# Will this change to a Trainium2 kernel pass its check?

The kernel runs 3 model parts in a row (loftr, wavlm, wan) on the 8 cores of one Trainium2 chip. It is written with Tile and Bass and kept as a source tree under src/, which a build step joins into one file. The check builds it, runs it in the instruction-level simulator with the race detector on, and compares the outputs with a reference. The source before the change passes.

## The change

~~~diff
--- a/src/schedule.py
+++ b/src/schedule.py
@@ -39,39 +39,37 @@
     with s.block(h, "stream_loftr_o", gate=l["l_got"]):
         loftr_front.later_loads(s, l, ins, ("o", "mup"))
     loftr.queries(h, k, l)
-    with h.section("small_wavlm", [s.late]):
-        wavlm_loads.small_loads(h, s.late, nc.scalar, k, w, ins)
     loftr.prefix(h, k, l)
     exchange.scatter(tc, (l["l_pab"][:, :], l["l_pre"][:, :]), pattern=exchange.ROWS)
     loftr.inside(h, k, l)
     wan.mem_columns(h, k, n)
-    with h.section("small_wan", [s.late]):
-        wan_loads.vector_rows(h, s.late, nc.scalar, k["rows2"], ins)
-    with s.block(h, "stream_wavlm", gate=l["l_pab"]):
+    with s.block(h, "stream_wavlm", gate=l["l_pab"], small=s.late):
         loftr_front.later_loads(s, l, ins, ("mdown",))
+        wavlm_loads.bias_loads(s.late, nc.sync, w, ins)
         wavlm_loads.loads(s, w, ins, ("k", "v", "q"))
+        wavlm_loads.small_loads(h, s.late, nc.sync, k, w, ins)
+        wan_loads.vector_rows(h, s.late, nc.sync, k["rows2"], ins)
         wan_loads.slot_columns(h, s, n, ins)
     loftr.closing(h, k, l, n)
     with s.block(h, "stream_wavlm_o"):
         wavlm_loads.loads(s, w, ins, ("o",))
-    wavlm.vector_table(h, k, w)
-    wan.cond(h, k, n)
     wavlm.project(h, s, k, w, l["l_y"], l["l_y"][:, :, 0:NA])
     exchange.gather(tc, (flat(w["w_kg"]), flat3(w["w_ks"])), (w["w_vg"][:, :, :], w["w_vs"][:, :]))
     loftr.rows_out(h, k, l)
-    wan.keep_warm(h, k, 14)
+    wavlm.vector_table(h, k, w)
+    wan.keep_warm(h, k, 10)
     exchange.quiet_gather(
         tc, n["n_kv2g"][:, :, :, :, :].rearrange("p t a r c -> p (t a) r c"), flat(n["n_kvs2"], "p t a c -> p (t a) c"),
         "R p j c -> S p j R c", w["w_vg"][:, :, :])
-    wavlm.attention(h, s, k, w, l["l_y"], l["l_y"][:, :, 0:NA])
+    wavlm.attention(h, k, w, l["l_y"], l["l_y"][:, :, 0:NA])
     with s.block(h, "stream_mod", gate=w["w_vg"], small=s.late):
         wavlm_loads.ffn_loads(s, w, ins)
         wan_loads.mod_columns(s, n, ins, 0)
         wan_loads.mod_columns(s, n, ins, 1)
         wan_loads.late_small(h, s.late, nc.sync, n, ins)
     exchange.gather(tc, *((flat(w[f"w_xg{c}"]), flat3(w[f"w_nb{c}"])) for c in range(2)))
+    wan.cond(h, k, n)
     wan.modulation(h, k, n)
-    wan.cross_keys(h, k, n)
     exchange.gather(tc, (n["n_modg"][:, :].rearrange("p (r c) -> p r c", r=8), n["n_msend"][:, :]), stream="mod")
     exchange.quiet_gather(tc, y0_all[:, :, :], l["l_ynat"][:, :], "R p f -> S R p f", w["w_xg1"][:, :, :, :])
     with s.block(h, "stream_slots", gate=w["w_xg1"]):
@@ -79,44 +77,48 @@
     wavlm.feed_forward(h, k, w)
     exchange.scatter(tc, *((flat(w[f"w_parts{c}"]), flat(w[f"w_part{c}"])) for c in range(2)))
     wan.spread(h, k, n)
-    wan.fold(h, n, range(0, 6))
+    wan.fold(h, n, range(0, 3))
     wan.keep_warm(h, k, 8)
     with s.block(h, "stream_o", gate=w["w_parts1"]):
-        wan_loads.square(s, n, ins, "o", range(0, 2))
+        wan_loads.square(s, n, ins, "o", range(0, 1))
     wavlm.finish(h, k, w)
     wan.input_norm(h, k, n, w)
     exchange.gather(tc, (flat(n["n_ng"]), flat3(n["n_wn"])))
-    wan.rope_tables(h, k, n)
+    wan.fold(h, n, range(3, 6))
+    wan.keep_warm(h, k, 12)
     with s.block(h, "stream_cq", gate=n["n_ng"]):
-        wan_loads.square(s, n, ins, "cq", range(3, 4))
-        wan_loads.square(s, n, ins, "o", range(2, 3))
-    wan.keep_warm(h, k, 8)
+        wan_loads.square(s, n, ins, "o", range(1, 3))
     wan.queries_keys(h, k, n)
     exchange.gather(tc, (n["n_sg"][:, :], n["n_srow"][:, :]), pattern="R p f -> S (R p) f")
     wan.values_rope(h, k, n)
     wan.keep_warm(h, k, 6, bank=5)
     with s.block(h, "stream_co", gate=n["n_sg"]):
         wan_loads.square(s, n, ins, "o", range(3, 4))
-        wan_loads.square(s, n, ins, "co", range(0, 2))
+        wan_loads.square(s, n, ins, "cq", range(3, 4))
+        wan_loads.square(s, n, ins, "co", range(0, 3))
     wan.self_attention(h, k, n)
     exchange.scatter(tc, (flat(n["n_recv"]), flat(n["n_send"])))
-    wan.keep_warm(h, k, 10)
+    wan.normal_keys(h, k, n)
+    wan.turn_keys(h, k, n)
+    wan.keep_warm(h, k, 3)
     wan.zeros(h, n)
     wavlm.rows_out(h, k, w)
     with s.block(h, "stream_last", gate=n["n_recv"]):
-        wan_loads.square(s, n, ins, "co", range(2, 4))
+        wan_loads.square(s, n, ins, "co", range(3, 4))
     wan.token_stages(h, k, n, w)
     with s.block(h, "stream_ffn"):
         wan_loads.feed_forward(s, n, ins)
     exchange.gather(tc, *((flat(n[f"n_hg{c}"]), flat3(n[f"n_h3{c}"])) for c in range(4)))
     exchange.quiet_gather(tc, y1_all[:, :, :], w["w_ynat"][:, :], "R p f -> S R p f", n["n_hg3"][:, :, :, :])
+    y0 = outs[0]
+    gate = nc.sync.keepalive_nop([nc.sync.lower_ap(n["n_hg3"][:, :, :, :])])
+    with tc.issue_after(gate.ins):
+        nc.sync.dma_start(out=y0[0:512, :].rearrange("(r p) f -> r p f", p=NA), in_=y0_all[:, 0:NA, :])
+        nc.sync.dma_start(out=y0[512:640, :].rearrange("(r p) f -> r p f", p=NB), in_=y0_all[:, NA:, :])
+        nc.sync.dma_start(out=outs[1][:, :].rearrange("(r p) f -> r p f", p=NA), in_=y1_all[:, :, :])
     wan.keep_warm(h, k, 10)
     wan.feed_forward(h, k, n)
     exchange.scatter(tc, *((flat(n[f"n_parts{c}"]), flat(n[f"n_part{c}"])) for c in range(4)))
-    y0 = outs[0]
-    nc.scalar.dma_start(out=y0[0:512, :].rearrange("(r p) f -> r p f", p=NA), in_=y0_all[:, 0:NA, :])
-    nc.scalar.dma_start(out=y0[512:640, :].rearrange("(r p) f -> r p f", p=NB), in_=y0_all[:, NA:, :])
-    nc.scalar.dma_start(out=outs[1][:, :].rearrange("(r p) f -> r p f", p=NA), in_=y1_all[:, :, :])
     wan.finish(h, k, n)
     exchange.gather(tc, (n["n_yall"][:, :, :], n["n_ynat"][:, :]))
     for half in range(2):
--- a/src/wan/crosskv.py
+++ b/src/wan/crosskv.py
@@ -34,29 +34,26 @@
         lane, copy = (act, nc.scalar.copy) if tt else (dve, nc.vector.tensor_copy)
         lane.wait(h.pe, counts[tt])
         lane.holds(t["n_kvs2"], at=lane.up(copy(t["n_kvs2"][:, tt, :, :], bank[:, 0:384].rearrange("p (a c) -> p a c", a=2))))
-def keys(h, k, t, banks):
+def _rows(t, tt):
+    return t["n_kv2g"][:, tt, 0, :, :].rearrange("p r c -> p (r c)")
+def normal_keys(h, k, t):
+    nc, act, dve = h.nc, h.act, h.dve
+    vecs = k["vecs2"]
+    nc.vector.tensor_tensor(t["n_gg"][:, :], vecs[:, G_CQ : G_CQ + 12], vecs[:, G_CK : G_CK + 12], ALU.mult)
+    for tt in range(2):
+        act.then(nc.scalar.activation(t["n_junk"][:, :], _rows(t, tt), ACT.Square, accum_out=t["n_r2"][:, tt : tt + 1]))
+    dve.wait(act, norms.rsqrt(h, t["n_r2"][:, :], t["n_r2"][:, :], 1.0 / D, EPS))
+    for tt in range(2):
+        ins = nc.vector.tensor_scalar(_rows(t, tt), _rows(t, tt), t["n_r2"][:, tt : tt + 1], None, ALU.mult)
+    dve.up(ins)
+def turn_keys(h, k, t, banks):
     nc, pe, act, dve = h.nc, h.pe, h.act, h.dve
-    vecs = k["vecs2"]
-    dve.up(nc.vector.tensor_tensor(t["n_gg"][:, :], vecs[:, G_CQ : G_CQ + 12], vecs[:, G_CK : G_CK + 12], ALU.mult))
-    gains = dve.n
-    for tt in range(2):
-        src = t["n_kv2g"][:, tt, 0, :, :].rearrange("p r c -> p (r c)")
-        act.then(nc.scalar.activation(t["n_junk"][:, :], src, ACT.Square, accum_out=t["n_r2"][:, tt : tt + 1]))
-    scale = norms.rsqrt(h, t["n_r2"][:, :], t["n_r2"][:, :], 1.0 / D, EPS)
-    dve.wait(act, scale)
-    for tt in range(2):
-        src = t["n_kv2g"][:, tt, 0, :, :].rearrange("p r c -> p (r c)")
-        ins = nc.vector.tensor_scalar(src, src, t["n_r2"][:, tt : tt + 1], None, ALU.mult)
-    pe.wait(dve, dve.up(ins))
-    act.wait(dve, gains)
-    free = {}
-    for b in range(3):
-        bank = banks[b]
+    for b, bank in enumerate(banks):
         view = bank[:, :].bitcast(BF16)
         for i in range(4):
             head = b * 4 + i
             for tt in range(2):
-                src = t["n_kv2g"][:, tt, 0, :, :].rearrange("p r c -> p (r c)")[:, head * 128 : head * 128 + 128]
+                src = _rows(t, tt)[:, head * 128 : head * 128 + 128]
                 ins = nc.tensor.transpose(view[:, i * 256 + tt * 128 : i * 256 + tt * 128 + 128], src, k["ident"][:, :])
         turned = pe.up(ins)
         lane = act if b % 2 else dve
--- a/src/wan/layer.py
+++ b/src/wan/layer.py
@@ -26,12 +26,17 @@
         h.pe.holds(*_names(t, "mem", "memT"), k["ident"], *h.bank[0:3])
         h.act.holds(t["n_memT"], h.bank[1])
         h.dve.holds(t["n_memT"], h.bank[0], h.bank[2])
-def cross_keys(h, k, t):
-    with h.section("wan_keys"):
-        crosskv.keys(h, k, t, h.bank[0:3])
+def normal_keys(h, k, t):
+    with h.section("wan_normal_keys"):
+        crosskv.normal_keys(h, k, t)
+        h.act.holds(*_names(t, "kv2g", "junk", "r2"))
+        h.dve.holds(*_names(t, "kv2g", "gg", "r2"), k["vecs2"])
+def turn_keys(h, k, t):
+    with h.section("wan_turn_keys"):
+        crosskv.turn_keys(h, k, t, h.bank[0:3])
         h.pe.holds(t["n_kv2g"], k["ident"], *h.bank[0:3])
-        h.act.holds(*_names(t, "kv2g", "junk", "r2", "gg", "k2T"), *h.bank[0:3])
-        h.dve.holds(*_names(t, "kv2g", "gg", "r2", "k2T"), k["vecs2"], *h.bank[0:3])
+        h.act.holds(*_names(t, "gg", "k2T"), h.bank[1])
+        h.dve.holds(*_names(t, "gg", "k2T"), h.bank[0], h.bank[2])
 def spread(h, k, t):
     with h.section("wan_spread"):
         mod.slot_bias(h, k, t, h.bank[5], mod.spread(h, t))
--- a/src/wavlm/attend.py
+++ b/src/wavlm/attend.py
@@ -2,14 +2,15 @@
 from src.common import attend
 from src.wavlm.config import N
 BF16 = mybir.dt.bfloat16
-def window_attention(h, s, k, t):
+def window_attention(h, k, t):
     nc, pe, act, dve = h.nc, h.pe, h.act, h.dve
     first = (h.me(nc.tensor) // 4) * 4
-    window = h.me(nc.sync) // 4
+    mine = h.me(nc.gpsimd) // 4
     vg = t["w_vg"][:, :, :].rearrange("p (w a b) f -> p w a b f", w=2, a=2)
     for b in range(2):
-        s.v.up(nc.sync.dma_start(out=t["w_vn"][b * 64 : b * 64 + 64, :, :], in_=vg[:, window, :, b, :]), 16)
-    s.v.holds(t["w_vn"], t["w_vg"])
+        ins = nc.gpsimd.tensor_copy(t["w_vn"][b * 64 : b * 64 + 64, :, :], vg[:, mine, :, b, :])
+    values = h.pool.up(ins)
+    h.pool.holds(t["w_vn"], t["w_vg"], at=values)
     def score(pair, out):
         nc.tensor.matmul(out, lhsT=k["flip"][:, :], rhs=t["w_pos"][:, pair, :], start=True, stop=False, skip_group_check=True)
         return nc.tensor.matmul(
@@ -19,7 +20,7 @@
     done = attend.weights(
         h, k, score=score, banks=h.bank[0:3], p=t["w_p"], pT=t["w_pT"], neg=t["w_neg"], total=t["w_sum"], turn_banks=h.bank[3:5],
     )
-    pe.wait(s.v, s.v.n)
+    pe.wait(h.pool, values)
     for part in range(2):
         bank = h.bank[part]
         pe.wait(*done[part])
--- a/src/wavlm/layer.py
+++ b/src/wavlm/layer.py
@@ -21,10 +21,10 @@
         h.nc.gpsimd.memset(k["rows2"][:, :], 0.0)
         h.pool.up(h.nc.gpsimd.memset(t["w_qbd"][:, :, :, :], 0.0))
         h.pool.holds(t["w_qbd"], k["rows2"])
-def attention(h, s, k, t, src, view):
-    with h.section("wavlm_attend", [s.v]):
+def attention(h, k, t, src, view):
+    with h.section("wavlm_attend"):
         used = [*h.bank[0:5], *h.bank[6:8]]
-        attend.window_attention(h, s, k, t)
+        attend.window_attention(h, k, t)
         close.project(h, k, t, view)
         h.table(GELU)
         h.pe.holds(*_names(t, "kg", "qbd", "pos", "p", "vn", "pT", "mixT", "wo", "bias", "x1b", "sq"), *used)
--- a/src/wavlm/qkv.py
+++ b/src/wavlm/qkv.py
@@ -9,13 +9,15 @@
 def ffn_loads(s, t, ins):
     for name in ("up", "down"):
         s.halves(("w", name), t["w_w" + name], ins["wavlm_w_" + name], parts=1)
+def bias_loads(lane, engine, t, ins):
+    for i, b in enumerate(("b_q", "b_k", "b_v", "b_o", "b_down")):
+        if b != "b_v":
+            lane.up(engine.dma_start(out=t["w_bias"][:, i, :], in_=ins["wavlm_" + b].rearrange("(n p) -> n p", p=128)), 16)
+    lane.up(engine.dma_start(out=t["w_bv"][0:1, :], in_=ins["wavlm_b_v"].unsqueeze(0)), 16)
+    lane.holds(t["w_bias"], t["w_bv"])
 def small_loads(h, lane, engine, k, t, ins):
     def up(dst, src):
         lane.up(engine.dma_start(out=dst, in_=src), 16)
-    for i, b in enumerate(("b_q", "b_k", "b_v", "b_o", "b_down")):
-        if b != "b_v":
-            up(t["w_bias"][:, i, :], ins["wavlm_" + b].rearrange("(n p) -> n p", p=128))
-    up(t["w_bv"][0:1, :], ins["wavlm_b_v"].unsqueeze(0))
     me = h.me(engine)
     pos = ins["wavlm_pos_bias"]
     for hh in range(2):
@@ -24,7 +26,7 @@
     for name, row in (("g_a", 0), ("b_a", 6), ("g_m", 12), ("b_m", 18), ("b_up", 24)):
         vec = ins["wavlm_" + name].rearrange("(n p) -> n p", p=128)
         up(k["rows2"][row : row + vec.shape[0], :], vec)
-    lane.holds(t["w_bias"], t["w_pos"], t["w_bv"], k["rows2"])
+    lane.holds(t["w_pos"], k["rows2"])
 def project(h, s, k, t, x):
     nc, pe, act, dve = h.nc, h.pe, h.act, h.dve
     def product(bank, name, row):
~~~

## Review

Nothing has been printed yet beyond the change itself, which moves loads, key stages and output copies. This look reads src/schedule.py lines 1 to 75: in which order are the sections issued before the change?

~~~text
$ cat -n src/schedule.py | sed -n '1,75p'
1	from src.common import consts, exchange
2	from src.common.arena import Arena, BF16
3	from src.common.lanes import Hands, Lane
4	from src.common.stream import Stream
5	from src.loftr import front as loftr_front
6	from src.loftr import layer as loftr
7	from src.loftr import plan as loftr_plan
8	from src.loftr.config import NA, NB
9	from src.wan import layer as wan
10	from src.wan import loads as wan_loads
11	from src.wan import plan as wan_plan
12	from src.wavlm import layer as wavlm
13	from src.wavlm import plan as wavlm_plan
14	from src.wavlm import qkv as wavlm_loads
15	def flat(t, pattern="p a b c -> p a (b c)"):
16	    return t[:, :, :, :].rearrange(pattern)
17	def flat3(t):
18	    return t[:, :, :].rearrange("p a b -> p (a b)")
19	def run(tc, ins, outs):
20	    nc = tc.nc
21	    arena = Arena(nc)
22	    h = Hands(tc)
23	    s = Stream(tc)
24	    s.small, s.rows, s.late, s.v = (Lane(tc, None, n) for n in ("small", "rows", "late", "v"))
25	    k = arena.plan(consts.ROWS)
26	    l, w, n = arena.plan(loftr_plan.ROWS), arena.plan(wavlm_plan.ROWS), arena.plan(wan_plan.ROWS)
27	    ins = {name: v[:] for name, v in ins.items()}
28	    ins["table"] = nc.inline_tensor(consts.table_data(), name="table_in")[:, :]
29	    ins["percore"] = nc.inline_tensor(consts.per_core_data().reshape(8 * 128, consts.PER_CORE), name="percore_in")[:, :]
30	    y0_all = nc.dram_tensor("y0_all", [8, 80, 768], BF16)
31	    y1_all = nc.dram_tensor("y1_all", [8, 64, 768], BF16)
32	    loftr.opening(h, s, k, l, ins)
33	    with s.block(h, "stream_loftr", small=s.late):
34	        wan_loads.mem_rows(s, n, ins)
35	        wan_loads.cross_columns(s, n, ins)
36	        wan_loads.bias_rows(s.late, nc.sync, n, ins)
37	    wavlm.zeros(h, k, w)
38	    exchange.scatter(tc, (l["l_got"][:, :], l["l_send"][:, :]), pattern=exchange.ROWS)
39	    with s.block(h, "stream_loftr_o", gate=l["l_got"]):
40	        loftr_front.later_loads(s, l, ins, ("o", "mup"))
41	    loftr.queries(h, k, l)
42	    with h.section("small_wavlm", [s.late]):
43	        wavlm_loads.small_loads(h, s.late, nc.scalar, k, w, ins)
44	    loftr.prefix(h, k, l)
45	    exchange.scatter(tc, (l["l_pab"][:, :], l["l_pre"][:, :]), pattern=exchange.ROWS)
46	    loftr.inside(h, k, l)
47	    wan.mem_columns(h, k, n)
48	    with h.section("small_wan", [s.late]):
49	        wan_loads.vector_rows(h, s.late, nc.scalar, k["rows2"], ins)
50	    with s.block(h, "stream_wavlm", gate=l["l_pab"]):
51	        loftr_front.later_loads(s, l, ins, ("mdown",))
52	        wavlm_loads.loads(s, w, ins, ("k", "v", "q"))
53	        wan_loads.slot_columns(h, s, n, ins)
54	    loftr.closing(h, k, l, n)
55	    with s.block(h, "stream_wavlm_o"):
56	        wavlm_loads.loads(s, w, ins, ("o",))
57	    wavlm.vector_table(h, k, w)
58	    wan.cond(h, k, n)
59	    wavlm.project(h, s, k, w, l["l_y"], l["l_y"][:, :, 0:NA])
60	    exchange.gather(tc, (flat(w["w_kg"]), flat3(w["w_ks"])), (w["w_vg"][:, :, :], w["w_vs"][:, :]))
61	    loftr.rows_out(h, k, l)
62	    wan.keep_warm(h, k, 14)
63	    exchange.quiet_gather(
64	        tc, n["n_kv2g"][:, :, :, :, :].rearrange("p t a r c -> p (t a) r c"), flat(n["n_kvs2"], "p t a c -> p (t a) c"),
65	        "R p j c -> S p j R c", w["w_vg"][:, :, :])
66	    wavlm.attention(h, s, k, w, l["l_y"], l["l_y"][:, :, 0:NA])
67	    with s.block(h, "stream_mod", gate=w["w_vg"], small=s.late):
68	        wavlm_loads.ffn_loads(s, w, ins)
69	        wan_loads.mod_columns(s, n, ins, 0)
70	        wan_loads.mod_columns(s, n, ins, 1)
71	        wan_loads.late_small(h, s.late, nc.sync, n, ins)
72	    exchange.gather(tc, *((flat(w[f"w_xg{c}"]), flat3(w[f"w_nb{c}"])) for c in range(2)))
73	    wan.modulation(h, k, n)
74	    wan.cross_keys(h, k, n)
75	    exchange.gather(tc, (n["n_modg"][:, :].rearrange("p (r c) -> p r c", r=8), n["n_msend"][:, :]), stream="mod")
~~~

src/schedule.py line 9 imports src/wan/layer.py as wan, and the change drops the one listed rope_tables statement. This look reads src/wan/layer.py: what do rope_tables, cross_keys, fold, keep_warm and queries_keys hold?

~~~text
$ cat -n src/wan/layer.py | sed -n '1,80p'
1	from src.common import ffn
2	from src.common.lanes import GELU, LN_EXP
3	from src.common.warm import warm
4	from src.wan import close, crosskv, mod, qkv, rope, selfatt, tokens
5	from src.wan.config import B_UP, KA, KB, KT, QA, QB, UP_ROWS, UP_TILES
6	def _names(t, *ns):
7	    return [t["n_" + n] for n in ns]
8	def cond(h, k, t):
9	    with h.section("wan_cond"):
10	        mod.silu(h, k, t)
11	        h.table(LN_EXP)
12	        h.act.holds(t["n_mods"], k["vecs2"])
13	        h.dve.holds(*_names(t, "sc", "mods"), k["vecs2"])
14	def modulation(h, k, t):
15	    with h.section("wan_mod"):
16	        mod.columns(h, k, t, h.bank[7])
17	        h.pe.holds(*_names(t, "wmod", "sc"), h.bank[7])
18	        h.dve.holds(t["n_msend"], k["vecs2"], h.bank[7])
19	def keep_warm(h, k, count, bank=7):
20	    with h.section("warm"):
21	        warm(h, k, h.bank[bank], count)
22	        h.pe.holds(k["ident"], h.bank[bank])
23	def mem_columns(h, k, t):
24	    with h.section("wan_mem"):
25	        crosskv.turn_mem(h, k, t, h.bank[0:3])
26	        h.pe.holds(*_names(t, "mem", "memT"), k["ident"], *h.bank[0:3])
27	        h.act.holds(t["n_memT"], h.bank[1])
28	        h.dve.holds(t["n_memT"], h.bank[0], h.bank[2])
29	def cross_keys(h, k, t):
30	    with h.section("wan_keys"):
31	        crosskv.keys(h, k, t, h.bank[0:3])
32	        h.pe.holds(t["n_kv2g"], k["ident"], *h.bank[0:3])
33	        h.act.holds(*_names(t, "kv2g", "junk", "r2", "gg", "k2T"), *h.bank[0:3])
34	        h.dve.holds(*_names(t, "kv2g", "gg", "r2", "k2T"), k["vecs2"], *h.bank[0:3])
35	def spread(h, k, t):
36	    with h.section("wan_spread"):
37	        mod.slot_bias(h, k, t, h.bank[5], mod.spread(h, t))
38	        h.pe.holds(*_names(t, "raw", "mod0"), h.bank[5])
39	        h.dve.holds(*_names(t, "mod0", "modg", "mods", "bslot", "btmp"), k["vecs2"], k["percore"], h.bank[5])
40	def fold(h, t, rows):
41	    with h.section("wan_fold"):
42	        mod.fold(h, t, rows)
43	        h.act.holds(*_names(t, "raw", "mods", "junk32"))
44	        h.dve.holds(*_names(t, "raw", "mods", "wf", "junk32"))
45	def rope_tables(h, k, t):
46	    with h.section("wan_tables"):
47	        rope.tables(h, k, t, h.bank[4:6])
48	        h.pe.holds(t["n_dup"], k["ident"], *h.bank[4:6])
49	        h.act.holds(t["n_cs"], h.bank[5])
50	        h.dve.holds(*_names(t, "csn", "dup", "cs"), h.bank[4])
51	def input_norm(h, k, t, w):
52	    with h.section("wan_input"):
53	        close.input_norm(h, k, t, w, lambda i: None)
54	        h.pe.holds(w["w_y"], w["w_sq"], k["ones"], *h.bank[6:8])
55	        h.act.holds(w["w_c"], w["w_sq"], w["w_rs"], h.bank[7])
56	        h.dve.holds(w["w_y"], w["w_c"], w["w_rs"], t["n_wn"], *h.bank[6:8])
57	def queries_keys(h, k, t):
58	    with h.section("wan_qk"):
59	        qkv.project(h, k, t)
60	        h.pe.holds(*_names(t, "ng", "wf", "sqr"), k["cols"], *h.bank[0:6])
61	        h.act.holds(*_names(t, "sqr", "bslot"), *h.bank[0:6])
62	        h.dve.holds(*_names(t, "kq", "bslot"), k["vecs2"], *h.bank[0:6])
63	def values_rope(h, k, t):
64	    with h.section("wan_rope"):
65	        done = []
66	        for i, slot in enumerate((KA, KB, QA, QB)):
67	            done.append(rope.rotate(
68	                h, k, t, at=qkv.AT[slot], n=qkv.WIDTH[slot], bank=h.bank[i], buffer=i % 2, free=done[i - 2] if i > 1 else 0,
69	                table=512 if slot == QB else 0))
70	        qkv.values(h, t)
71	        h.pe.holds(*_names(t, "ng", "wf", "kq"), k["swap"], *h.bank[0:4], *h.bank[6:8])
72	        h.act.holds(t["n_v"], *h.bank[6:8])
73	        h.pool.holds(*_names(t, "kq", "cs", "t1"))
74	        h.dve.holds(*_names(t, "v", "cs", "t1", "t2", "rot"), *h.bank[0:4], *h.bank[6:8])
75	def self_attention(h, k, t):
76	    with h.section("wan_selfatt"):
77	        keys, rq = selfatt.scales(h, k, t)
78	        selfatt.attention(h, k, t, keys, rq)
79	        h.pe.holds(*_names(t, "sg", "rot", "p", "v", "pT"), k["ones"], k["ident"], *h.bank)
80	        h.act.holds(*_names(t, "rk", "rq", "p", "neg", "tot", "pT", "send", "bslot"), *h.bank)
~~~

wan.rope_tables at lines 45 to 50 of src/wan/layer.py calls rope.tables and lets the Activation and DVE lanes hold n_cs. This look lists rope tables in src: where else is rope_tables called, and where are n_cs, n_csn and n_dup written and read?

~~~text
$ grep -rnE 'rope_tables|rope\.|"cs"|n_cs|n_dup|\bcsn\b|def tables|"dup"' src
src/wan/layer.py:45:def rope_tables(h, k, t):
src/wan/layer.py:47:        rope.tables(h, k, t, h.bank[4:6])
src/wan/layer.py:48:        h.pe.holds(t["n_dup"], k["ident"], *h.bank[4:6])
src/wan/layer.py:49:        h.act.holds(t["n_cs"], h.bank[5])
src/wan/layer.py:50:        h.dve.holds(*_names(t, "csn", "dup", "cs"), h.bank[4])
src/wan/layer.py:67:            done.append(rope.rotate(
src/wan/layer.py:73:        h.pool.holds(*_names(t, "kq", "cs", "t1"))
src/wan/layer.py:74:        h.dve.holds(*_names(t, "v", "cs", "t1", "t2", "rot"), *h.bank[0:4], *h.bank[6:8])
src/wan/rope.py:4:def tables(h, k, t, banks):
src/wan/rope.py:6:    out = t["n_dup"][:, :, :].rearrange("p a (i u) -> p a i u", u=2)
src/wan/rope.py:7:    dup = dve.up(nc.vector.tensor_copy(out, t["n_csn"][:, :, :].unsqueeze(3).to_broadcast([128, 12, 64, 2])))
src/wan/rope.py:12:            ins = nc.tensor.transpose(view[:, i * 128 : i * 128 + 128], t["n_dup"][:, b * 6 + i, :], k["ident"][:, :])
src/wan/rope.py:16:        lane.up(copy(t["n_cs"][:, b, :], view))
src/wan/rope.py:21:    cos, sin = (t["n_cs"][:, i, table : table + n] for i in (0, 1))
src/wan/plan.py:35:    ("n_csn", [128, 12, 64], BF16, "W1", 64512),
src/wan/plan.py:36:    ("n_dup", [128, 12, 128], BF16, "W2", 24576),
src/wan/plan.py:37:    ("n_cs", [128, 2, 768], BF16, "WM", 24576),
src/wan/loads.py:55:        lane.up(engine.dma_start(out=t["n_csn"][:, i * 6 : i * 6 + 4, :], in_=src), 16)
src/wan/loads.py:56:        lane.up(engine.dma_start(out=t["n_csn"][:, i * 6 + 4 : i * 6 + 6, :], in_=src[:, bass.ds(half * 2, 2), :]), 16)
src/wan/loads.py:57:    lane.holds(t["n_bias"], t["n_csn"])
src/schedule.py:89:    wan.rope_tables(h, k, n)
~~~

src/wan/layer.py lines 63 to 74 show that values_rope calls rope.rotate and lets the Pool and DVE lanes hold n_cs. This look reads src/wan/rope.py: what does tables write, and does rotate read that tile without any other writer?

~~~text
$ cat -n src/wan/rope.py | sed -n '1,60p'
1	from concourse import mybir
2	ALU = mybir.AluOpType
3	BF16 = mybir.dt.bfloat16
4	def tables(h, k, t, banks):
5	    nc, pe, act, dve = h.nc, h.pe, h.act, h.dve
6	    out = t["n_dup"][:, :, :].rearrange("p a (i u) -> p a i u", u=2)
7	    dup = dve.up(nc.vector.tensor_copy(out, t["n_csn"][:, :, :].unsqueeze(3).to_broadcast([128, 12, 64, 2])))
8	    pe.wait(dve, dup)
9	    for b, bank in enumerate(banks):
10	        view = bank[:, 0:384].bitcast(BF16)
11	        for i in range(6):
12	            ins = nc.tensor.transpose(view[:, i * 128 : i * 128 + 128], t["n_dup"][:, b * 6 + i, :], k["ident"][:, :])
13	        turned = pe.up(ins)
14	        lane, copy = (act, nc.scalar.copy) if b else (dve, nc.vector.tensor_copy)
15	        lane.wait(pe, turned)
16	        lane.up(copy(t["n_cs"][:, b, :], view))
17	def rotate(h, k, t, *, at, n, bank, buffer, free, table=0):
18	    nc, pe, dve, pool = h.nc, h.pe, h.dve, h.pool
19	    x = t["n_kq"][:, at : at + n]
20	    done = pe.up(nc.tensor.matmul(bank[:, 0:n], lhsT=k["swap"][:, :], rhs=x, start=True, stop=True))
21	    cos, sin = (t["n_cs"][:, i, table : table + n] for i in (0, 1))
22	    t1, t2 = (t[name][:, buffer, 0:n] for name in ("n_t1", "n_t2"))
23	    pool.wait(dve, free)
24	    first = pool.up(nc.gpsimd.tensor_tensor(t1, x, cos, ALU.mult))
25	    dve.wait(pe, done)
26	    dve.wait(dve, free)
27	    dve.then(nc.vector.tensor_tensor(t2, bank[:, 0:n], sin, ALU.mult))
28	    dve.wait(pool, first)
29	    return dve.up(nc.vector.tensor_tensor(t["n_rot"][:, at : at + n], t1, t2, ALU.add))
~~~

The section reads so far leave the memory placement of the tiles unseen, though src/schedule.py line 26 takes the n tiles from wan_plan.ROWS. This look lists the plan rows: at which offsets and with which sizes are these tiles placed?

~~~text
$ grep -rnE '"' src/wan/plan.py
3:    ("n_wmod", [128, 12, 1152], BF16, "W1", 36864),
4:    *((f"n_wo{q}", [128, 3, 1536], BF16, "W1", 9216 * q) for q in range(4)),
5:    *((f"n_wcq{q}", [128, 3, 1536], BF16, "W1", 36864 + 9216 * q) for q in range(4)),
6:    *((f"n_wco{q}", [128, 3, 1536], BF16, "W2", 9216 * q) for q in range(4)),
7:    ("n_wup", [128, 12, 560], BF16, "W1", 0),
8:    ("n_wdown", [112, 5, 1536], BF16, "W1", 13440),
9:    *((f"n_hg{c}", [128, 8, 3, 64], BF16, "W1", 36864 + 3072 * c) for c in range(4)),
10:    *((f"n_part{c}", [128, 8, 3, 64], BF16, "W1", 49152 + 3072 * c) for c in range(4)),
11:    *((f"n_parts{c}", [128, 8, 3, 64], BF16, "W1", 61440 + 3072 * c) for c in range(4)),
12:    ("n_raw", [128, 12, 3, 256], BF16, "W1", 0),
13:    ("n_wckv", [128, 12, 384], BF16, "WM", 18432),
14:    ("n_wf", [128, 6, 6, 128], BF16, "WF", 0),
15:    ("n_mem", [128, 2, 1536], BF16, "W2", 36864),
16:    ("n_memT", [128, 12, 256], BF16, "W2", 27648),
17:    ("n_junk", [128, 1536], BF16, "W1", 66048),
18:    ("n_junk32", [128, 2, 3, 128], F32, "W2", 30720),
19:    ("n_kvs2", [128, 2, 2, 192], BF16, "AC", 31232),
20:    ("n_kv2g", [128, 2, 2, 8, 192], BF16, "WM", 0),
21:    ("n_k2T", [128, 12, 256], BF16, "WM", 12288),
22:    ("n_modg", [128, 72], F32, "CK", 15456),
23:    ("n_mods", [128, 72], F32, "CK", 15744),
24:    ("n_sc", [128, 12], BF16, "CK", 16032),
25:    ("n_mod0", [128, 12], BF16, "CK", 16064),
26:    ("n_bslot", [128, 8], F32, "CK", 16096),
27:    ("n_btmp", [128, 6], F32, "CK", 16320),
28:    ("n_msend", [128, 9], F32, "CK", 16160),
29:    ("n_gg", [128, 12], F32, "CK", 16224),
30:    ("n_r2", [128, 2], F32, "CK", 16288),
31:    ("n_bias", [12, 4, 128], BF16, "CK", 7264),
32:    ("n_bckv", [1, 384], BF16, "CK", 5152),
33:    ("n_wn", [128, 6, 64], BF16, "AC", 29888),
34:    ("n_ng", [128, 8, 6, 64], BF16, "W2", 18432),
35:    ("n_csn", [128, 12, 64], BF16, "W1", 64512),
36:    ("n_dup", [128, 12, 128], BF16, "W2", 24576),
37:    ("n_cs", [128, 2, 768], BF16, "WM", 24576),
38:    ("n_kq", [128, 1792], BF16, "AC", 0),
39:    ("n_rot", [128, 1792], BF16, "AC", 3584),
40:    ("n_sqr", [128, 2, 512], BF16, "AC", 7168),
41:    ("n_t1", [128, 2, 512], BF16, "AC", 9216),
42:    ("n_t2", [128, 2, 512], BF16, "AC", 33472),
(69 lines in all)
~~~

The plan places tiles by offset: n_cs at WM 24576, n_wckv at WM 18432 of 9216 bytes, n_junk at W1 66048 inside n_wcq3 at W1 64512. Among the hazards are n_cs without a writer, n_junk over n_wcq3, and the Pool copy. What do the docs say of unwritten or stale reads?

~~~text
$ grep -rnE 'uninit|unwritten|never written|stale|owner|overlap|poison' docs
(library or docs, not printed)
~~~

docs 02-tile.md speaks of aliases by alloc_sbuf_tensor_at at line 154. Since the answer depends on the first error reported, the library side matters as well. This look searches the simulator stubs for the read check: when does it report?

~~~text
$ grep -rnE '[Uu]ninitiali[sz]ed|clobber|overwritten|another tensor|different tensor' lib/concourse
(library or docs, not printed)
~~~

lib/concourse/bass_interp_rust.pyi lines 453 and 462 say the default check raises for unwritten bytes or another tensor's, which bears on n_cs and n_junk. 02-tile.md line 154 speaks of aliases. This look reads lines 144 to 168 there: how does Tile order aliases?

~~~text
$ cat -n docs/trainium-docs/programming-models/02-tile.md | sed -n '144,168p'
(library or docs, not printed)
~~~

02-tile.md line 154 gives Tile's rule on aliases in sections with done=. src/schedule.py line 10 imports the wan loads. This look reads src/wan/loads.py: what do slot_columns and square write?

~~~text
$ cat -n src/wan/loads.py | sed -n '1,65p'
1	from concourse import bass
2	from src.common.stream import weight_view
3	from src.wan.config import B_MOD, B_SLOT, B_UP, COND, G_CK, G_CQ, G_SLOT
4	def slots(me):
5	    return (me // 2) * 3 + (me % 2) * 2, (me // 2) * 3 + 1
6	def vector_rows(h, lane, engine, rows, ins):
7	    lane.holds(rows)
8	    def up(dst, src):
9	        lane.up(engine.dma_start(out=dst, in_=src), 16)
10	    def lines(name):
11	        return ins["wan_" + name].rearrange("(n p) -> n p", p=128)
12	    up(rows[COND : COND + 12, :], ins["wan_cond"].rearrange("o (n p) -> (o n) p", p=128))
13	    up(rows[B_MOD : B_MOD + 9, :], lines("b_mod"))
14	    heads = slots(h.me(engine))
15	    for i, name in enumerate(("b_q", "b_k", "b_v")):
16	        for j in range(2):
17	            up(rows[B_SLOT + 2 * i + j : B_SLOT + 2 * i + j + 1, :], lines(name)[bass.ds(heads[j], 1), :])
18	    for i, name in enumerate(("g_qn", "g_kn")):
19	        for j in range(2):
20	            up(rows[G_SLOT + 2 * i + j : G_SLOT + 2 * i + j + 1, :], lines(name)[bass.ds(heads[j], 1), :])
21	    up(rows[G_CQ : G_CQ + 12, :], lines("g_cqn"))
22	    up(rows[G_CK : G_CK + 12, :], lines("g_ckn"))
23	    up(rows[B_UP : B_UP + 5, 0:112], ins["wan_b_up"].rearrange("(n p) -> n p", p=112))
24	def mem_rows(s, t, ins):
25	    s.halves(("n", "mem"), t["n_mem"], ins["wan_mem"], parts=1)
26	def cross_columns(s, t, ins):
27	    for i, name in enumerate(("w_ck", "w_cv")):
28	        s.load(t["n_wckv"][:, :, i * 192 : i * 192 + 192], weight_view(ins["wan_" + name]), t["n_wckv"])
29	def mod_columns(s, t, ins, part):
30	    src = weight_view(ins["wan_w_mod"])
31	    rows = slice(6 * part, 6 * part + 6)
32	    s.load(t["n_wmod"][:, rows, :], src[:, rows, :], t["n_wmod"])
33	def slot_columns(h, s, t, ins):
34	    me = h.me(h.nc.sync)
35	    first = (me // 2) * 3 + me % 2
36	    for i, name in enumerate(("w_q", "w_k", "w_v")):
37	        s.load(t["n_raw"][:, :, i, :], weight_view(ins["wan_" + name])[:, :, bass.ds(first * 128, 256)], t["n_raw"])
38	def square(s, t, ins, name, parts):
39	    src = weight_view(ins["wan_w_" + name])
40	    for q in parts:
41	        s.load(t[f"n_w{name}{q}"][:, :, :], src[:, 3 * q : 3 * q + 3, :], t[f"n_w{name}{q}"])
42	def feed_forward(s, t, ins):
43	    s.load(t["n_wup"][:, :, :], weight_view(ins["wan_w_up"]), t["n_wup"])
44	    s.load(t["n_wdown"][:, :, :], ins["wan_w_down"].rearrange("(k p) n -> p k n", p=112), t["n_wdown"])
45	def bias_rows(lane, engine, t, ins):
46	    for i, name in enumerate(("b_ck", "b_cv")):
47	        lane.up(engine.dma_start(out=t["n_bckv"][0:1, i * 192 : i * 192 + 192], in_=ins["wan_" + name].unsqueeze(0)), 16)
48	    lane.holds(t["n_bckv"])
49	def late_small(h, lane, engine, t, ins):
50	    for i, name in enumerate(("b_o", "b_cq", "b_co", "b_down")):
51	        lane.up(engine.dma_start(out=t["n_bias"][:, i, :], in_=ins["wan_" + name].rearrange("(n p) -> n p", p=128)), 16)
52	    half = h.me(engine) % 2
53	    for i, name in enumerate(("cos", "sin")):
54	        src = ins["wan_" + name].rearrange("(a p) d -> p a d", p=128)
55	        lane.up(engine.dma_start(out=t["n_csn"][:, i * 6 : i * 6 + 4, :], in_=src), 16)
56	        lane.up(engine.dma_start(out=t["n_csn"][:, i * 6 + 4 : i * 6 + 6, :], in_=src[:, bass.ds(half * 2, 2), :]), 16)
57	    lane.holds(t["n_bias"], t["n_csn"])
~~~

src/wan/layer.py lines 40 to 44 hand the row range on to mod.fold and hold n_junk32, n_raw and n_wf. This look reads src/wan/mod.py: which part of n_raw does each half of fold read, against the loads of n_wo at W1 0?

~~~text
$ cat -n src/wan/mod.py | sed -n '1,75p'
1	from concourse import bass, mybir
2	from src.common.consts import HALF
3	from src.wan.config import B_MOD, B_SLOT, COND, SCALE1, SCALE2, SHIFT1
4	ALU, ACT = mybir.AluOpType, mybir.ActivationFunctionType
5	def silu(h, k, t):
6	    nc, act, dve = h.nc, h.act, h.dve
7	    cond = k["vecs2"][:, COND : COND + 12]
8	    half = act.up(nc.scalar.activation(t["n_mods"][:, 0:12], cond, ACT.Tanh, scale=0.5))
9	    dve.wait(act, half)
10	    dve.then(nc.vector.tensor_scalar(t["n_mods"][:, 12:24], t["n_mods"][:, 0:12], 0.5, 0.5, ALU.mult, ALU.add))
11	    return dve.up(nc.vector.tensor_tensor(t["n_sc"][:, :], t["n_mods"][:, 12:24], cond, ALU.mult))
12	def columns(h, k, t, bank):
13	    nc, pe, dve = h.nc, h.pe, h.dve
14	    for n in range(9):
15	        for kk in range(12):
16	            ins = nc.tensor.matmul(
17	                bank[:, n : n + 1], lhsT=t["n_wmod"][:, kk, n * 128 : n * 128 + 128], rhs=t["n_sc"][:, kk : kk + 1],
18	                start=kk == 0, stop=kk == 11,
19	            )
20	    dve.wait(pe, pe.up(ins))
21	    dve.up(nc.vector.tensor_tensor(t["n_msend"][:, :], bank[:, 0:9], k["vecs2"][:, B_MOD : B_MOD + 9], ALU.add))
22	def spread(h, t):
23	    nc, dve = h.nc, h.dve
24	    g, m = t["n_modg"], t["n_mods"]
25	    nc.vector.tensor_copy(m[:, :], g[:, :])
26	    dve.then(nc.vector.tensor_copy(t["n_mod0"][:, :], g[:, SHIFT1 : SHIFT1 + 12]))
27	    for at in (SCALE1, SCALE2):
28	        ins = nc.vector.tensor_scalar(m[:, at : at + 12], g[:, at : at + 12], 1.0, None, ALU.add)
29	    return dve.up(ins)
30	def slot_bias(h, k, t, bank, ready):
31	    nc, pe, dve = h.nc, h.pe, h.dve
32	    pe.wait(dve, ready)
33	    for i in range(6):
34	        for kk in range(12):
35	            ins = nc.tensor.matmul(
36	                bank[:, i : i + 1], lhsT=t["n_raw"][:, kk, i // 2, (i % 2) * 128 : (i % 2) * 128 + 128],
37	                rhs=t["n_mod0"][:, kk : kk + 1], start=kk == 0, stop=kk == 11,
38	            )
39	    dve.wait(pe, pe.up(ins))
40	    pair = bank[:, 0:6].rearrange("p (a e) -> p a e", e=2)
41	    out = t["n_bslot"][:, 0:6].rearrange("p (a e) -> p a e", e=2)
42	    tmp = t["n_btmp"][:, 0:6].rearrange("p (a e) -> p a e", e=2)
43	    mask = [k["percore"][:, HALF + i : HALF + i + 1] for i in range(2)]
44	    for slot in range(2):
45	        ins = nc.vector.tensor_scalar(tmp[:, :, slot], pair[:, :, 0], mask[slot], None, ALU.mult)
46	    dve.then(ins)
47	    for slot in range(2):
48	        ins = nc.vector.scalar_tensor_tensor(out[:, :, slot], pair[:, :, 1], mask[1 - slot], tmp[:, :, slot], ALU.mult, ALU.add)
49	    dve.then(ins)
50	    return dve.up(nc.vector.tensor_tensor(t["n_bslot"][:, 0:6], t["n_bslot"][:, 0:6], k["vecs2"][:, B_SLOT : B_SLOT + 6], ALU.add))
51	def fold(h, t, rows):
52	    nc, act, dve = h.nc, h.act, h.dve
53	    wf = t["n_wf"][:, :, :, :].rearrange("p k (a e) c -> p k a e c", e=2)
54	    halves = [h.me(e) % 2 for e in (nc.scalar, nc.vector)]
55	    done = []
56	    for kk in rows:
57	        for slot in range(2):
58	            at = [x * 128 if slot == 0 else (1 - x) * 128 for x in halves]
59	            low = t["n_raw"][:, 6 + kk, :, bass.ds(at[0], 128)]
60	            top = t["n_raw"][:, kk, :, bass.ds(at[1], 128)]
61	            tmp = t["n_junk32"][:, slot, :, :]
62	            if len(done) > 1:
63	                act.wait(dve, done[-2])
64	            have = act.up(nc.scalar.activation(tmp, low, ACT.Copy, scale=t["n_mods"][:, SCALE1 + 6 + kk : SCALE1 + 7 + kk]))
65	            dve.wait(act, have)
66	            done.append(dve.up(nc.vector.scalar_tensor_tensor(
67	                wf[:, kk, :, slot, :], top, t["n_mods"][:, SCALE1 + kk : SCALE1 + kk + 1], tmp, ALU.mult, ALU.add)))
~~~

src/wan/mod.py lines 56 to 60 make the late fold read rows 3 to 5 and 9 to 11 of n_raw. bass_interp_rust.pyi lines 453 and 462 were pointed to by the grep for uninitialized reads. This look reads around them: does the stub say that bytes of another tensor raise by default?

~~~text
$ cat -n lib/concourse/bass_interp_rust.pyi | sed -n '448,472p'
(library or docs, not printed)
~~~

The reader of n_wcq3, which n_junk overlaps, was not shown; src/wan/layer.py line 4 imports tokens. This look reads src/wan/tokens.py: which function reads n_wcq3, so that the writes of n_junk at W1 66048 to 69120 can reach a later read?

~~~text
$ cat -n src/wan/tokens.py | sed -n '1,60p'
1	import math
2	from concourse import mybir
3	from src.common import attend, matmul, norms
4	from src.common.warm import filler
5	from src.wan.config import D, EPS, GATE1, KT, N, SCALE, SCALE2, SHIFT2
6	ALU, ACT = mybir.AluOpType, mybir.ActivationFunctionType
7	def tiles(bank, n=N):
8	    return bank[:, 0 : 6 * n].rearrange("p (k n) -> p k n", n=n)
9	def quarters(t, name):
10	    return lambda k: t[f"n_w{name}{k // 3}"][:, k % 3, :]
11	def gated(h, t, *, banks, done, gate, base, out):
12	    nc, dve = h.nc, h.dve
13	    counts = []
14	    for b, bank in enumerate(banks):
15	        cols = slice(6 * b, 6 * b + 6)
16	        dve.wait(h.pe, done[b])
17	        dve.then(nc.vector.tensor_tensor(
18	            t[out][:, cols, :], tiles(bank), t["n_mods"][:, gate + 6 * b : gate + 6 * b + 6].unsqueeze(2).to_broadcast([128, 6, N]), ALU.mult))
19	        counts.append(dve.up(nc.vector.tensor_tensor(t[out][:, cols, :], t[out][:, cols, :], base(b), ALU.add)))
20	    return counts
21	def halves(wait, counts):
22	    return [lambda c=c: wait(c) for c in counts]
23	def output(h, k, t, y):
24	    nc, pe, act, dve = h.nc, h.pe, h.act, h.dve
25	    recv = t["n_recv"]
26	    pairs = recv[:, :, :, :].rearrange("p (j e) a n -> p j e a n", e=2)
27	    mixB = dve.up(nc.vector.tensor_tensor(t["n_mixB"][:, :, :], pairs[:, :, 0, 1, :], pairs[:, :, 1, 1, :], ALU.add))
28	    def mix(head):
29	        j, i = divmod(head, 3)
30	        return t["n_mixB"][:, j, :] if i == 1 else recv[:, 2 * j + i // 2, 0, :]
31	    done = matmul.square(
32	        h, banks=h.bank[2:4], w=quarters(t, "o"), x=mix, bias=t["n_bias"][:, 0, :], pick=k["pick64"],
33	        ready=[lambda: pe.wait(dve, mixB), lambda: None])
34	    pe.holds(*(t[f"n_wo{q}"] for q in range(4)), t["n_recv"], at=done[1])
35	    x2 = gated(h, t, banks=h.bank[2:4], done=done, gate=GATE1, base=lambda b: y, out="n_x2")
36	    counts = []
37	    for b in range(2):
38	        act.wait(dve, x2[b])
39	        counts.append(act.up(nc.scalar.copy(t["n_x2b"][:, 6 * b : 6 * b + 6, :], t["n_x2"][:, 6 * b : 6 * b + 6, :])))
40	    return counts
41	def queries(h, k, t, x2b):
42	    nc, pe, act, dve = h.nc, h.pe, h.act, h.dve
43	    banks = h.bank[5:7]
44	    done = matmul.square(
45	        h, banks=banks, w=quarters(t, "cq"), x=t["n_x2b"], bias=t["n_bias"][:, 1, :], pick=k["pick64"],
46	        ready=halves(lambda c: pe.wait(act, c), x2b))
47	    pe.holds(*(t[f"n_wcq{q}"] for q in range(4)), at=done[1])
48	    total = h.bank[7][:, 0:N]
49	    for b, bank in enumerate(banks):
50	        act.wait(pe, done[b])
51	        sq = act.up(nc.scalar.activation(t["n_sq"][:, 6 * b : 6 * b + 6, :], tiles(bank), ACT.Square))
52	        pe.wait(act, sq)
53	        for i in range(6):
54	            kk = 6 * b + i
55	            ins = nc.tensor.matmul(total, lhsT=k["ones"][:, :], rhs=t["n_sq"][:, kk, :], start=kk == 0, stop=kk == KT - 1)
56	    act.wait(pe, pe.up(ins))
57	    scale = norms.rsqrt(h, t["n_rs"][:, :], total, 1.0 / D, EPS, factor=math.log(SCALE))
58	    dve.wait(act, scale)
59	    rs = t["n_rs"][:, :].unsqueeze(1).unsqueeze(1).to_broadcast([128, 3, 2, N])
60	    for b, bank in enumerate(banks):
~~~

The lines show matmul.square in tokens.queries (src/wan/tokens.py lines 44 to 46) as the reader of n_wcq3. By stub lines 461 to 463, a read that finds bytes last written through another tensor raises by default. The question left is whether the run reports a bad read, likely at the late fold, or something earlier.

## Verdict

1. The change splits wan.fold into rows 0 to 2 and 3 to 5, moves the late half behind stream_o, drops rope_tables, moves the key normalising behind stream_co, and moves small loads to nc.sync.
2. Before, fold finished n_raw before any n_wo load. n_raw lies at W1 0 with rows of 3*256*2 = 1536 bytes, and mod.py lines 59 and 60 read rows 6+kk and kk. The late half reads rows 3 to 5, bytes 4608 to 9216. n_wo0 fills W1 0 to 9216 in stream_o, which now comes first. Tile keeps that order, so fold reads n_wo0's bytes: this likely fires, and weighs most.
3. schedule.py line 89 was the one call of rope_tables, and rope.py line 16 the one writer of n_cs. rope.rotate still reads it, at WM 24576, where n_wckv (WM 18432 to 27648) lay: this likely fires too.
4. n_junk (W1 66048 to 69120) is written after the load of n_wcq3 (W1 64512 to 73728), which tokens.queries reads: this should fire later.
5. The Pool copies have pe.wait(h.pool, values). Whether the Pool copy or the sync queue blocks was not traced through the collectives and stays open, judged unlikely.
6. By default the simulator raises where one of these reads finds bytes last written through another tensor.

Forecast: bad read.

## The check

~~~text
tile_stack_loftr_wavlm_wan.py: 37 modules, 1911 lines
E   concourse.bass_interp.WorkerFailure: Worker process crashed during simulation: 1 (exit code 1), 2 (exit code 1), 3 (exit code 1), 4 (exit code 1), 5 (exit code 1), 6 (exit code 1), 7 (exit code 1), 8 (exit code 1)
E   Worker 1 raised RuntimeError: Attempt to read data for sbuf tensor timed_kernel/n_raw_211 (id: 124) accessed memory that's potentially conflicting with
E     - timed_kernel/n_wo0_185 (debug: Some(OpDebugInfo(OpDebugInfoData { op_name: None, tensorizer_id: None, filename: Some("tile_stack_loftr_wavlm_wan.py"), lineno: Some(25), bass_funcname: Some("common_arena__Arena.place"), kernel_name: Some("test_tile_stack_loftr_wavlm_wan:timed_kernel"), 
E    [len(self.mem_ids) = 186]
E   caused by RuntimeError: in instruction I-1864: OpDebugInfo(OpDebugInfoData { op_name: None, tensorizer_id: None, filename: Some("tile_stack_loftr_wavlm_wan.py"), lineno: Some(1076), bass_funcname: Some("wan_mod__fold"), kernel_name: Some("test_tile_stack_loftr_wavlm_wan:timed_kernel"), 
E   (The other workers' errors are in this exception's `raised`, and on stderr.)
1 failed
~~~

## Finding the cause

The run confirmed a read of n_raw in wan_mod__fold that found bytes of n_wo0, as predicted for the late fold. This look reads lines 70 to 125 of src/schedule.py in the changed state: which exact lines hold the early load and the late fold?

~~~text
$ cat -n src/schedule.py | sed -n '70,125p'
70	    exchange.gather(tc, *((flat(w[f"w_xg{c}"]), flat3(w[f"w_nb{c}"])) for c in range(2)))
71	    wan.cond(h, k, n)
72	    wan.modulation(h, k, n)
73	    exchange.gather(tc, (n["n_modg"][:, :].rearrange("p (r c) -> p r c", r=8), n["n_msend"][:, :]), stream="mod")
74	    exchange.quiet_gather(tc, y0_all[:, :, :], l["l_ynat"][:, :], "R p f -> S R p f", w["w_xg1"][:, :, :, :])
75	    with s.block(h, "stream_slots", gate=w["w_xg1"]):
76	        wan_loads.square(s, n, ins, "cq", range(0, 3))
77	    wavlm.feed_forward(h, k, w)
78	    exchange.scatter(tc, *((flat(w[f"w_parts{c}"]), flat(w[f"w_part{c}"])) for c in range(2)))
79	    wan.spread(h, k, n)
80	    wan.fold(h, n, range(0, 3))
81	    wan.keep_warm(h, k, 8)
82	    with s.block(h, "stream_o", gate=w["w_parts1"]):
83	        wan_loads.square(s, n, ins, "o", range(0, 1))
84	    wavlm.finish(h, k, w)
85	    wan.input_norm(h, k, n, w)
86	    exchange.gather(tc, (flat(n["n_ng"]), flat3(n["n_wn"])))
87	    wan.fold(h, n, range(3, 6))
88	    wan.keep_warm(h, k, 12)
89	    with s.block(h, "stream_cq", gate=n["n_ng"]):
90	        wan_loads.square(s, n, ins, "o", range(1, 3))
91	    wan.queries_keys(h, k, n)
92	    exchange.gather(tc, (n["n_sg"][:, :], n["n_srow"][:, :]), pattern="R p f -> S (R p) f")
93	    wan.values_rope(h, k, n)
94	    wan.keep_warm(h, k, 6, bank=5)
95	    with s.block(h, "stream_co", gate=n["n_sg"]):
96	        wan_loads.square(s, n, ins, "o", range(3, 4))
97	        wan_loads.square(s, n, ins, "cq", range(3, 4))
98	        wan_loads.square(s, n, ins, "co", range(0, 3))
99	    wan.self_attention(h, k, n)
100	    exchange.scatter(tc, (flat(n["n_recv"]), flat(n["n_send"])))
101	    wan.normal_keys(h, k, n)
102	    wan.turn_keys(h, k, n)
103	    wan.keep_warm(h, k, 3)
104	    wan.zeros(h, n)
105	    wavlm.rows_out(h, k, w)
106	    with s.block(h, "stream_last", gate=n["n_recv"]):
107	        wan_loads.square(s, n, ins, "co", range(3, 4))
108	    wan.token_stages(h, k, n, w)
109	    with s.block(h, "stream_ffn"):
110	        wan_loads.feed_forward(s, n, ins)
111	    exchange.gather(tc, *((flat(n[f"n_hg{c}"]), flat3(n[f"n_h3{c}"])) for c in range(4)))
112	    exchange.quiet_gather(tc, y1_all[:, :, :], w["w_ynat"][:, :], "R p f -> S R p f", n["n_hg3"][:, :, :, :])
113	    y0 = outs[0]
114	    gate = nc.sync.keepalive_nop([nc.sync.lower_ap(n["n_hg3"][:, :, :, :])])
115	    with tc.issue_after(gate.ins):
116	        nc.sync.dma_start(out=y0[0:512, :].rearrange("(r p) f -> r p f", p=NA), in_=y0_all[:, 0:NA, :])
117	        nc.sync.dma_start(out=y0[512:640, :].rearrange("(r p) f -> r p f", p=NB), in_=y0_all[:, NA:, :])
118	        nc.sync.dma_start(out=outs[1][:, :].rearrange("(r p) f -> r p f", p=NA), in_=y1_all[:, :, :])
119	    wan.keep_warm(h, k, 10)
120	    wan.feed_forward(h, k, n)
121	    exchange.scatter(tc, *((flat(n[f"n_parts{c}"]), flat(n[f"n_part{c}"])) for c in range(4)))
122	    wan.finish(h, k, n)
123	    exchange.gather(tc, (n["n_yall"][:, :, :], n["n_ynat"][:, :]))
124	    for half in range(2):
125	        dst = outs[2][:, half * 768 : half * 768 + 768].rearrange("(r p) f -> p r f", p=NA)
~~~

The verdict output named fold, n_raw and n_wo0, and the earlier trace left n_junk over n_wcq3 and n_cs without a writer. This look lists the plans that place tiles in WM and W1: would any tile meet n_junk at WM 24576?

~~~text
$ grep -rnE '"(WM|W1)", [0-9]|"(WM|W1)"' src
src/wan/plan.py:3:    ("n_wmod", [128, 12, 1152], BF16, "W1", 36864),
src/wan/plan.py:4:    *((f"n_wo{q}", [128, 3, 1536], BF16, "W1", 9216 * q) for q in range(4)),
src/wan/plan.py:5:    *((f"n_wcq{q}", [128, 3, 1536], BF16, "W1", 36864 + 9216 * q) for q in range(4)),
src/wan/plan.py:7:    ("n_wup", [128, 12, 560], BF16, "W1", 0),
src/wan/plan.py:8:    ("n_wdown", [112, 5, 1536], BF16, "W1", 13440),
src/wan/plan.py:9:    *((f"n_hg{c}", [128, 8, 3, 64], BF16, "W1", 36864 + 3072 * c) for c in range(4)),
src/wan/plan.py:10:    *((f"n_part{c}", [128, 8, 3, 64], BF16, "W1", 49152 + 3072 * c) for c in range(4)),
src/wan/plan.py:11:    *((f"n_parts{c}", [128, 8, 3, 64], BF16, "W1", 61440 + 3072 * c) for c in range(4)),
src/wan/plan.py:12:    ("n_raw", [128, 12, 3, 256], BF16, "W1", 0),
src/wan/plan.py:13:    ("n_wckv", [128, 12, 384], BF16, "WM", 18432),
src/wan/plan.py:17:    ("n_junk", [128, 1536], BF16, "W1", 66048),
src/wan/plan.py:20:    ("n_kv2g", [128, 2, 2, 8, 192], BF16, "WM", 0),
src/wan/plan.py:21:    ("n_k2T", [128, 12, 256], BF16, "WM", 12288),
src/wan/plan.py:35:    ("n_csn", [128, 12, 64], BF16, "W1", 64512),
src/wan/plan.py:37:    ("n_cs", [128, 2, 768], BF16, "WM", 24576),
src/wan/plan.py:46:    ("n_pT", [128, 4, 768], BF16, "WM", 18432),
src/wan/plan.py:68:    ("n_hid", [112, 5, 512], BF16, "WM", 18432),
src/wan/plan.py:71:    ("n_yall", [128, 8, 768], BF16, "WM", 0),
src/loftr/plan.py:3:    ("l_wk", [128, 6, 768], BF16, "W1", 0),
src/loftr/plan.py:4:    ("l_wv", [128, 6, 768], BF16, "W1", 9216),
src/loftr/plan.py:5:    ("l_wq", [128, 6, 768], BF16, "W1", 18432),
src/loftr/plan.py:6:    ("l_wo", [128, 6, 768], BF16, "W1", 27648),
src/loftr/plan.py:7:    ("l_wup", [128, 6, 1536], BF16, "W1", 36864),
src/loftr/plan.py:8:    ("l_wdown", [128, 12, 768], BF16, "W1", 55296),
src/loftr/plan.py:22:    ("l_qa", [128, 12, 128], BF16, "WM", 0),
src/loftr/plan.py:23:    ("l_qb", [128, 12, 128], BF16, "WM", 3072),
src/loftr/plan.py:30:    ("l_sm", [80, 12, 128], BF16, "WM", 6144),
~~~

The verdict output is cut in the middle of its messages. This look searches check.log for the other workers' errors: do they name the same pair of tensors, and does any line name another read or race?

~~~text
$ grep -rnE 'Attempt to read|RaceCondition|SemaphoreRace|raised|caused by|timed_kernel/' check.log
33:RuntimeError: Attempt to read data for sbuf tensor timed_kernel/n_raw_211 (id: 124) accessed memory that's potentially conflicting with
53:RuntimeError: Attempt to read data for sbuf tensor timed_kernel/n_raw_211 (id: 124) accessed memory that's potentially conflicting with
73:RuntimeError: Attempt to read data for sbuf tensor timed_kernel/n_raw_211 (id: 124) accessed memory that's potentially conflicting with
93:RuntimeError: Attempt to read data for sbuf tensor timed_kernel/n_raw_211 (id: 124) accessed memory that's potentially conflicting with
113:RuntimeError: Attempt to read data for sbuf tensor timed_kernel/n_raw_211 (id: 124) accessed memory that's potentially conflicting with
133:RuntimeError: Attempt to read data for sbuf tensor timed_kernel/n_raw_211 (id: 124) accessed memory that's potentially conflicting with
153:RuntimeError: Attempt to read data for sbuf tensor timed_kernel/n_raw_211 (id: 124) accessed memory that's potentially conflicting with
173:RuntimeError: Attempt to read data for sbuf tensor timed_kernel/n_raw_211 (id: 124) accessed memory that's potentially conflicting with
190:E   Worker 1 raised RuntimeError: Attempt to read data for sbuf tensor timed_kernel/n_raw_211 (id: 124) accessed memory that's potentially conflicting with
191:E     - timed_kernel/n_wo0_185 (debug: Some(OpDebugInfo(OpDebugInfoData { op_name: None, tensorizer_id: None, filename: Some("tile_stack_loftr_wavlm_wan.py"), lineno: Some(25), bass_funcname: Some("common_arena__Arena.place"), kernel_name: Some("test_tile_stack_loftr_wavlm_wan:tim
193:E   caused by RuntimeError: in instruction I-1864: OpDebugInfo(OpDebugInfoData { op_name: None, tensorizer_id: None, filename: Some("tile_stack_loftr_wavlm_wan.py"), lineno: Some(1076), bass_funcname: Some("wan_mod__fold"), kernel_name: Some("test_tile_stack_loftr_wavlm_wan:timed_
194:E   (The other workers' errors are in this exception's `raised`, and on stderr.)
~~~

src/schedule.py line 89 was the one listed call of rope_tables before the change, and rope.py line 16 the one listed writer of n_cs. This look searches the changed src: is rope_tables called anywhere now, and where is n_cs named?

~~~text
$ grep -rnE 'rope_tables|n_cs"|"cs"|n_csn' src
src/wan/layer.py:50:def rope_tables(h, k, t):
src/wan/layer.py:54:        h.act.holds(t["n_cs"], h.bank[5])
src/wan/layer.py:55:        h.dve.holds(*_names(t, "csn", "dup", "cs"), h.bank[4])
src/wan/layer.py:78:        h.pool.holds(*_names(t, "kq", "cs", "t1"))
src/wan/layer.py:79:        h.dve.holds(*_names(t, "v", "cs", "t1", "t2", "rot"), *h.bank[0:4], *h.bank[6:8])
src/wan/rope.py:7:    dup = dve.up(nc.vector.tensor_copy(out, t["n_csn"][:, :, :].unsqueeze(3).to_broadcast([128, 12, 64, 2])))
src/wan/rope.py:16:        lane.up(copy(t["n_cs"][:, b, :], view))
src/wan/rope.py:21:    cos, sin = (t["n_cs"][:, i, table : table + n] for i in (0, 1))
src/wan/plan.py:35:    ("n_csn", [128, 12, 64], BF16, "W1", 64512),
src/wan/plan.py:37:    ("n_cs", [128, 2, 768], BF16, "WM", 24576),
src/wan/loads.py:55:        lane.up(engine.dma_start(out=t["n_csn"][:, i * 6 : i * 6 + 4, :], in_=src), 16)
src/wan/loads.py:56:        lane.up(engine.dma_start(out=t["n_csn"][:, i * 6 + 4 : i * 6 + 6, :], in_=src[:, bass.ds(half * 2, 2), :]), 16)
src/wan/loads.py:57:    lane.holds(t["n_bias"], t["n_csn"])
~~~

The grep answered that nothing calls rope_tables now, the printed lines of check.log name n_raw in each report and n_wo0 once, at line 191, and the W1 and WM rows show n_wo2 starting where n_raw ends and n_junk of the same size as n_cs at WM 24576. The question for this run is whether a quarter of n_wo outside n_raw, a restored table step and n_junk at WM 24576 clear the three stale reads.

The message names n_raw, read in wan_mod__fold, and n_wo0 as last writer. n_raw fills W1 0 to 12*1536 = 18432; n_wo0 fills W1 0 to 9216. The change split fold, and schedule.py line 87 now folds rows 3 to 5 after line 83 loaded n_wo0, so rows 3 to 5 of n_raw (4608 to 9216) were lost. n_wo2 starts at 2*9216 = 18432, clear of n_raw, so it can be the early load. The change likely leaves two more reads of the same kind: rope_tables lost its call although values_rope reads n_cs, and normal_keys writes n_junk at W1 66048 after line 97 loads n_wcq3 there. n_junk fits WM 24576, since n_cs is read by values_rope before it.

~~~diff
--- a/src/schedule.py
+++ b/src/schedule.py
@@ -80,14 +80,15 @@
     wan.fold(h, n, range(0, 3))
     wan.keep_warm(h, k, 8)
     with s.block(h, "stream_o", gate=w["w_parts1"]):
-        wan_loads.square(s, n, ins, "o", range(0, 1))
+        wan_loads.square(s, n, ins, "o", range(2, 3))
     wavlm.finish(h, k, w)
     wan.input_norm(h, k, n, w)
     exchange.gather(tc, (flat(n["n_ng"]), flat3(n["n_wn"])))
     wan.fold(h, n, range(3, 6))
+    wan.rope_tables(h, k, n)
     wan.keep_warm(h, k, 12)
     with s.block(h, "stream_cq", gate=n["n_ng"]):
-        wan_loads.square(s, n, ins, "o", range(1, 3))
+        wan_loads.square(s, n, ins, "o", range(0, 2))
     wan.queries_keys(h, k, n)
     exchange.gather(tc, (n["n_sg"][:, :], n["n_srow"][:, :]), pattern="R p f -> S (R p) f")
     wan.values_rope(h, k, n)
--- a/src/wan/plan.py
+++ b/src/wan/plan.py
@@ -14,7 +14,7 @@
     ("n_wf", [128, 6, 6, 128], BF16, "WF", 0),
     ("n_mem", [128, 2, 1536], BF16, "W2", 36864),
     ("n_memT", [128, 12, 256], BF16, "W2", 27648),
-    ("n_junk", [128, 1536], BF16, "W1", 66048),
+    ("n_junk", [128, 1536], BF16, "WM", 24576),
     ("n_junk32", [128, 2, 3, 128], F32, "W2", 30720),
     ("n_kvs2", [128, 2, 2, 192], BF16, "AC", 31232),
     ("n_kv2g", [128, 2, 2, 8, 192], BF16, "WM", 0),
~~~

The late fold likely finds its own n_raw rows, the rotation finds n_cs written by rope_tables, and the cross queries find n_wcq3 intact. The check then likely passes; what remains open is a clash further on that the earlier stop has hidden, in the key stages or the output copies.

~~~text
tile_stack_loftr_wavlm_wan.py: 37 modules, 1912 lines
Relative error of output 0 in the simulator: 3.018e-03
Relative error of output 1 in the simulator: 8.436e-03
Relative error of output 2 in the simulator: 8.074e-03
1 passed
~~~

The fix was run again with one part left out at a time (lines of the changed kernel):
- src/schedule.py:83: needed; without it: E   concourse.bass_interp.WorkerFailure: Worker process crashed during simulation: 1 (exit code 1), 2 (exit code 1), 3 (exit code 1), 4 (exit code 1), 5 (exit code 1), 6 (exit code 1), 7 (exit code 1)
- src/schedule.py:88: needed; without it: E   concourse.bass_interp.WorkerFailure: Worker process crashed during simulation: 1 (exit code 1), 2 (exit code 1), 3 (exit code 1), 4 (exit code 1), 5 (exit code 1), 6 (exit code 1), 7 (exit code 1)
- src/schedule.py:90: needed; without it: E   concourse.bass_interp.WorkerFailure: Worker process crashed during simulation: 1 (exit code 1), 2 (exit code 1), 4 (exit code 1), 5 (exit code 1), 7 (exit code 1)
- src/wan/plan.py:17: needed; without it: E   concourse.bass_interp.WorkerFailure: Worker process crashed during simulation: 1 (exit code 1), 2 (exit code 1), 3 (exit code 1), 4 (exit code 1), 5 (exit code 1), 6 (exit code 1), 7 (exit code 1)

## Why

In src/schedule.py the change folds rows 3 to 5 at line 87, after stream_o has loaded n_wo0 at line 83. n_raw starts at W1 0 with 1536 bytes per row, so its rows 3 to 5 lie at 4608 to 9216, inside n_wo0's W1 0 to 9216. The failing run names this pair, in wan_mod__fold.

The change also drops the call of rope_tables, which writes n_cs, and writes n_junk after the load of n_wcq3 on shared W1 bytes. The patch mends all three and passes; without the restored call or the moved n_junk the run crashed, but the printed lines name no tensors there.

In these runs the fold failed where n_wo0 was loaded over n_raw rows still to be folded, and held where the loads of n_wo0 and n_wo1 came after the last fold.

Read before the verdict: src/schedule.py:1-75, src/wan/layer.py:1-80, src/wan/rope.py:1-60, docs/trainium-docs/programming-models/02-tile.md:144-168, src/wan/loads.py:1-65, src/wan/mod.py:1-75, lib/concourse/bass_interp_rust.pyi:448-472, src/wan/tokens.py:1-60.
